# Will this change to a Trainium2 kernel pass its check?

The kernel runs 3 model parts in a row (internvit, dcn, santa) on the 8 cores of one Trainium2 chip. It is written with Tile and Bass and kept as a source tree under src/, which a build step joins into one file. The check builds it, runs it in the instruction-level simulator with the race detector on, and compares the outputs with a reference. The source before the change passes.

## The change

~~~diff
--- a/src/dcn/plan.py
+++ b/src/dcn/plan.py
@@ -3,12 +3,12 @@
 def buffers():
     return [
         Buf("dcn_bc0p1", [128, 2], F32, "load", "dcn_first"),
-        Buf("dcn_xT", [128, 8, 8, 64], BF16, "iv_up0", "dcn_first"),
+        Buf("dcn_xT", [128, 8, 8, 64], BF16, "iv_proj1", "dcn_first"),
         Buf("dcn_own", [128, 2, 8, 64], BF16, "dcn_first", "dcn_first"),
         Buf("dcn_hid1", [128, 2, 8, 64], BF16, "dcn_first", "dcn_deep3"),
-        Buf("dcn_hid1r", [128, 8, 2, 64], BF16, "iv_up0", "dcn_deep2"),
+        Buf("dcn_hid1r", [128, 8, 2, 64], BF16, "iv_proj1", "dcn_deep2"),
         Buf("dcn_x1", [128, 2, 8, 64], BF16, "dcn_first", "dcn_deep3"),
-        Buf("dcn_x1r", [128, 8, 2, 64], BF16, "iv_up0", "dcn_cross1"),
+        Buf("dcn_x1r", [128, 8, 2, 64], BF16, "iv_proj1", "dcn_cross1"),
         Buf("dcn_hid2", [128, 8, 64], BF16, "dcn_deep2", "dcn_deep3"),
         Buf("dcn_x2", [128, 16, 64], BF16, "dcn_cross1", "dcn_join"),
         Buf("dcn_c", [128, 16, 64], BF16, "dcn_cross1", "sa_norm"),
--- a/src/internvit/front.py
+++ b/src/internvit/front.py
@@ -24,32 +24,33 @@
     pairs = norm_in.turn_rows(env, turns)
     qkv.values(env, 0, mms)
     norm_in.spread(env, 1, pairs)
-    units.early_maxima()
     qkv.keys_queries(env, 1, mms)
-    qkv.values(env, 1, mms)
-    return units, mms
-def vectors(env, ring):
-    for page in (0, 1):
-        env.vectors.turn(page, ring)
-    proj.scaled_biases(env)
-    fold.bias(env, ring)
-    fold.gain(env)
-    for half in (0, 1):
-        proj.residual(env, half, ring)
+    units.early_maxima(0)
+    qkv.values(env, 1, mms, lambda: units.early_maxima(1))
+    return units
 def attention(env, units):
     sb = env.sb
     env.stream.enter("iv_attend0", 8)
     units.late_maxima()
-    first = Project(env, 0, units.row)
-    steps = {11: first.project, 12: first.center, 13: first.send}
+    first = Project(env, 0, units.plain)
+    steps = {
+        9: [
+            lambda: env.exchange.scatter(sb["iv_mixr0"][:], sb["iv_mixT"][:, 0]),
+            lambda: env.vectors.turn(0, units.plain),
+            lambda: env.vectors.turn(1, units.plain),
+        ],
+        10: [lambda: proj.scaled_biases(env), lambda: proj.residual(env, 0, units.plain)],
+        11: [lambda: fold.bias(env, units.plain), lambda: fold.gain(env), first.project],
+        12: [first.center],
+        13: [first.send],
+        14: [lambda: proj.residual(env, 1, units.plain)],
+    }
     for k in range(16):
         if k % 4 == 0 and k:
             env.stream.enter(f"iv_attend{k // 4}")
         units.slot(k)
-        if k == 8:
-            env.exchange.scatter(sb["iv_mixr0"][:], sb["iv_mixT"][:, 0])
-        if k in steps:
-            steps[k]()
+        for step in steps.get(k, []):
+            step()
     units.finish()
     env.exchange.scatter(sb["iv_mixr1"][:], sb["iv_mixT"][:, 1])
 
--- a/src/internvit/plan.py
+++ b/src/internvit/plan.py
@@ -17,11 +17,11 @@
         Buf("iv_early", [128, 18], F32, "load", "iv_norm"),
         Buf("iv_v", [128, 8, 256], BF16, "load", "iv_attend3"),
         Buf("iv_mixT", [128, 2, 8, 64], BF16, "iv_attend0", "iv_down0"),
-        Buf("iv_own", [64, 2, 1024], BF16, "load", "iv_norm"),
+        Buf("iv_own", [64, 2, 1024], BF16, "load", "iv_attend3"),
         Buf("iv_lsb_a", [128, 8], F32, "load", "iv_proj1"),
         Buf("iv_lsb_m", [128, 8], F32, "load", "iv_proj1"),
-        Buf("iv_bm", [128, 8], BF16, "iv_norm", "iv_norm"),
-        Buf("iv_bup", [128, 4], F32, "iv_norm", "iv_up1"),
+        Buf("iv_bm", [128, 8], BF16, "iv_attend2", "iv_proj0"),
+        Buf("iv_bup", [128, 4], F32, "iv_attend2", "iv_up1"),
     ]
     out += [Buf(f"iv_tops{u}", [128, 4, 2], F32, "load", "iv_attend3") for u in range(4)]
     out += [Buf(f"iv_x{t}", [128, 1024], BF16, "load", "iv_norm") for t in range(8)]
@@ -36,8 +36,8 @@
     proj, up, down, finish = (("iv_proj0", "iv_proj1"), ("iv_up0", "iv_up1"), ("iv_down0", "iv_down1"), ("iv_finish0", "sa_norm"))
     normed = ("iv_attend3", "iv_down0")
     out += halves("iv_mixr", [128, 8, 64], BF16, ("load", "load"), proj)
-    out += halves("iv_xb", [128, 8, 64], F32, ("iv_norm", "iv_norm"), normed)
-    out += halves("iv_xbb", [128, 8, 64], F32, ("iv_norm", "iv_norm"), normed)
+    out += halves("iv_xb", [128, 8, 64], F32, ("iv_attend2", "iv_attend2"), normed)
+    out += halves("iv_xbb", [128, 8, 64], F32, ("iv_attend2", "iv_attend2"), normed)
     out += halves("iv_x1", [128, 8, 64], BF16, proj, normed)
     out += halves("iv_x1b", [128, 8, 64], F32, proj, finish)
     out += halves("iv_c", [128, 8, 64], BF16, proj, normed)
@@ -45,10 +45,10 @@
     out += halves("iv_tmp", [128, 8, 64], F32, proj, finish)
     out += halves("iv_inv_m", [128, 2, 64], F32, proj, normed)
     out += halves("iv_h2", [128, 8, 64], BF16, proj, down)
-    out += halves("iv_h2all", [128, 8, 8, 64], BF16, ("load", "iv_up0"), up)
+    out += halves("iv_h2all", [128, 8, 8, 64], BF16, ("load", "iv_proj1"), up)
     out += halves("iv_hid", [128, 4, 512], BF16, up, down)
     out += halves("iv_part", [128, 8, 8, 64], BF16, down, ("iv_down1", "dcn_cross1"))
-    out += halves("iv_recv", [128, 8, 512], BF16, ("iv_up0", "iv_up0"), finish)
+    out += halves("iv_recv", [128, 8, 512], BF16, ("iv_proj1", "iv_proj1"), finish)
     out += halves("iv_yT", [128, 8, 64], BF16, finish, ("sa_norm", "sa_norm"))
     out += halves("iv_rows", [64, 1024], BF16, ("sa_norm", "sa_norm"), ("sa_finish", "sa_finish"))
     return out
--- a/src/internvit/qkv.py
+++ b/src/internvit/qkv.py
@@ -21,12 +21,14 @@
         for h in (0, 1):
             rows = slice(64 * h, 64 * h + 64)
             evac.biased(nc, "dve" if h else "act", sb[f"iv_{name}{h}"][0:64, tokens], ps[rows, :], bias[rows, :])
-def values(env, half, ring):
+def values(env, half, ring, between=None):
     nc, sb = env.nc, env.sb
     ps = ring.next([128, 4, 128])
     for i in range(4):
         t = 4 * half + i
         accumulate(nc, ps[:, i, :], [(sb["iv_hT"][:, c, t * 128 : (t + 1) * 128], sb["iv_wv"][:, c, :]) for c in range(CHUNKS)])
+        if between and i == 1:
+            between()
     out = sb["iv_v"][:, 4 * half : 4 * half + 4, :].rearrange("p t (g e) -> p t g e", e=64)
     for h in (0, 1):
         bias = repeat(sb["iv_bv"][:, 64 * h : 64 * h + 64], 1, 4)
--- a/src/internvit/scores.py
+++ b/src/internvit/scores.py
@@ -2,27 +2,28 @@
 from src.common.tokens import CUTS, pick
 from src.internvit.config import SCALE
 UNITS = [(0, 0), (0, 1), (1, 0), (1, 1)]
-AHEAD = 6
+AHEAD = 7
 class Attention:
     def __init__(self, env):
         self.env, self.nc, self.sb = env, env.nc, env.sb
-        self.plain, self.shifted = env.banks.ring(0, 1), env.banks.ring(2, 4)
-        self.mixed, self.row = env.banks.ring(6), env.banks.ring(7)
-        self.scores, self.acc = {}, {}
+        self.plain, self.shifted, self.mixed = env.banks.ring(0, 1), env.banks.ring(2, 4), env.banks.ring(6, 7)
+        self.scores, self.acc, self.rows = {}, {}, {}
     def row_maxima(self, u, i, b):
         half, h = UNITS[u]
         q, k, t = self.sb[f"iv_q{h}"], self.sb[f"iv_k{h}"], 4 * half + i
         ps = self.plain.next([128, 512])
         self.nc.tensor.matmul(ps[:], q[:, t * 128 : (t + 1) * 128], k[:, b * 512 : (b + 1) * 512], start=True, stop=True)
         softmax.row_max(self.nc, self.sb[f"iv_tops{u}"][:, i, b : b + 1], ps[:])
+    def least(self, u):
+        softmax.minus_max(self.nc, self.sb[f"iv_max{UNITS[u][1]}"][:, :, 64:65], self.sb[f"iv_tops{u}"][:])
+    def turn_maxima(self, u):
+        ps = self.rows[u] = self.plain.next([65, 4, 128])
+        for i in range(4):
+            self.nc.tensor.matmul(ps[:, i, :], self.sb[f"iv_max{UNITS[u][1]}"][:, i, :], self.env.consts.identity[:], start=True, stop=True)
     def shift(self, u):
         half, h = UNITS[u]
-        nc, top = self.nc, self.sb[f"iv_max{h}"]
-        softmax.minus_max(nc, top[:, :, 64:65], self.sb[f"iv_tops{u}"][:])
-        ps = self.row.next([65, 4, 128])
-        for i in range(4):
-            nc.tensor.matmul(ps[:, i, :], top[:, i, :], self.env.consts.identity[:], start=True, stop=True)
-        nc.scalar.copy(self.sb[f"iv_q{h}"][64:65, half * 512 : (half + 1) * 512], ps[64:65].rearrange("p i n -> p (i n)"))
+        ps = self.rows.pop(u)
+        self.nc.scalar.copy(self.sb[f"iv_q{h}"][64:65, half * 512 : (half + 1) * 512], ps[64:65].rearrange("p i n -> p (i n)"))
     def shifted_scores(self, slot):
         u, pair = divmod(slot, 4)
         half, h = UNITS[u]
@@ -51,19 +52,27 @@
         for first, n, row in CUTS[half]:
             out = self.sb["iv_mixT"][mine, half, :, first : first + n]
             self.nc.vector.tensor_mul(out, pick(acc[mine, :], half, first, n, row), pick(inv[mine, 0, :], half, first, n, row))
-    def early_maxima(self):
-        for u in (0, 1):
-            for i in range(4):
-                self.row_maxima(u, i, 0)
+    def early_maxima(self, u):
+        for i in range(4):
+            self.row_maxima(u, i, 0)
     def late_maxima(self):
         for i in range(4):
             self.row_maxima(0, i, 1)
+        self.least(0)
+        self.row_maxima(1, 0, 1)
+        self.turn_maxima(0)
         self.shift(0)
-        for i in range(2):
+        for i in (1, 2):
             self.row_maxima(1, i, 1)
         self.shifted_scores(0)
     def slot(self, k):
         self.weights(k)
+        if k % 4 == 2 and k < 14:
+            self.shift(k // 4 + 1)
+        if k % 4 == 1 and k > 4:
+            self.divide(k // 4 - 1)
+        if k % 4 == 1 and k < 13:
+            self.least(k // 4 + 1)
         if k < 15:
             self.shifted_scores(k + 1)
         u, i = divmod(k + AHEAD, 4)
@@ -72,10 +81,8 @@
                 self.row_maxima(u, i, b)
         if k:
             self.gather_values(k - 1)
-        if i == 0 and 1 <= u - 1 < 4:
-            self.shift(u - 1)
-        if k and k % 4 == 0:
-            self.divide(k // 4 - 1)
+        if k % 4 == 1 and k < 13:
+            self.turn_maxima(k // 4 + 1)
     def finish(self):
         self.gather_values(15)
         self.divide(3)
--- a/src/schedule.py
+++ b/src/schedule.py
@@ -22,7 +22,7 @@
 from src.santa import norm as sa_norm
 from src.santa import plan as sa_plan
 from src.santa import weights as sa_weights
-STAGES = ["load", "iv_norm", "iv_attend0", "iv_attend1", "iv_attend2", "iv_proj0", "iv_attend3", "iv_up0", "iv_proj1", "iv_down0"]
+STAGES = ["load", "iv_norm", "iv_attend0", "iv_attend1", "iv_attend2", "iv_proj0", "iv_attend3", "iv_proj1", "iv_up0", "iv_down0"]
 STAGES += ["iv_up1", "iv_finish0", "iv_down1", "dcn_first", "dcn_deep2", "dcn_cross1", "dcn_deep3", "dcn_join"]
 STAGES += ["sa_norm", "sa_up", "sa_down", "sa_finish"]
 LAYOUT = {"y0_0": (64, 1024), "y0_1": (64, 1024), "y1": (64, 2048), "y2": (24, 2048)}
@@ -40,11 +40,8 @@
         stack.enter_context(tc.manual_schedule(engines={ENG.PE, ENG.Activation, ENG.DVE}))
         setup(env)
         with env.exchange.open([sb["iv_mixr0"][:], sb["iv_mixr1"][:], sb["iv_h2all0"][:]], 3, "first"):
-            units, ring = front.keys_and_values(env)
-            front.vectors(env, ring)
-            dcn_first.bias_plus_one(env)
+            units = front.keys_and_values(env)
             front.attention(env, units)
-        env.stream.enter("iv_up0")
         landing = [sb[n][:] for n in ("iv_h2all1", "iv_recv0", "iv_recv1", "dcn_xT", "dcn_hid1r", "dcn_x1r")]
         with env.exchange.open(landing, 6, "second"):
             perceptron(env)
@@ -70,15 +67,17 @@
 def perceptron(env):
     ring, small = env.banks.ring(0, 1, 2, 3, 4, 5), env.banks.ring(6, 7)
     second = front.Project(env, 1, small)
-    mlp.up(env, 0, ring, (0, 1))
     second.project()
+    env.stream.enter("iv_up0", 4)
+    mlp.up(env, 0, ring, (0,))
+    second.center()
+    mlp.up(env, 0, ring, (1,))
+    second.send()
     mlp.up(env, 0, ring, (2, 3))
-    second.center()
     env.stream.enter("iv_down0")
-    mlp.down(env, 0, ring, range(2))
-    second.send()
-    mlp.down(env, 0, ring, range(2, 8))
+    mlp.down(env, 0, ring)
     send_part(env, 0)
+    dcn_first.bias_plus_one(env)
     env.stream.enter("iv_up1")
     mlp.up(env, 1, ring)
     env.stream.enter("iv_finish0")
~~~

## Review

The change moves iv_own, iv_bm, iv_bup, iv_xb and several landing tiles to other stages, gives bank 7 to the mixed ring, and reorders the attention loop. What does src/internvit/scores.py hold before the change?

~~~text
$ cat -n src/internvit/scores.py | sed -n '1,80p'
1	from src.common import softmax
2	from src.common.tokens import CUTS, pick
3	from src.internvit.config import SCALE
4	UNITS = [(0, 0), (0, 1), (1, 0), (1, 1)]
5	AHEAD = 6
6	class Attention:
7	    def __init__(self, env):
8	        self.env, self.nc, self.sb = env, env.nc, env.sb
9	        self.plain, self.shifted = env.banks.ring(0, 1), env.banks.ring(2, 4)
10	        self.mixed, self.row = env.banks.ring(6), env.banks.ring(7)
11	        self.scores, self.acc = {}, {}
12	    def row_maxima(self, u, i, b):
13	        half, h = UNITS[u]
14	        q, k, t = self.sb[f"iv_q{h}"], self.sb[f"iv_k{h}"], 4 * half + i
15	        ps = self.plain.next([128, 512])
16	        self.nc.tensor.matmul(ps[:], q[:, t * 128 : (t + 1) * 128], k[:, b * 512 : (b + 1) * 512], start=True, stop=True)
17	        softmax.row_max(self.nc, self.sb[f"iv_tops{u}"][:, i, b : b + 1], ps[:])
18	    def shift(self, u):
19	        half, h = UNITS[u]
20	        nc, top = self.nc, self.sb[f"iv_max{h}"]
21	        softmax.minus_max(nc, top[:, :, 64:65], self.sb[f"iv_tops{u}"][:])
22	        ps = self.row.next([65, 4, 128])
23	        for i in range(4):
24	            nc.tensor.matmul(ps[:, i, :], top[:, i, :], self.env.consts.identity[:], start=True, stop=True)
25	        nc.scalar.copy(self.sb[f"iv_q{h}"][64:65, half * 512 : (half + 1) * 512], ps[64:65].rearrange("p i n -> p (i n)"))
26	    def shifted_scores(self, slot):
27	        u, pair = divmod(slot, 4)
28	        half, h = UNITS[u]
29	        ps = self.scores[slot] = self.shifted.next([128, 2, 512])
30	        for j in (0, 1):
31	            t = 2 * pair + j
32	            lhsT, rhs = self.sb[f"iv_k{h}"][:, t * 128 : (t + 1) * 128], self.sb[f"iv_q{h}"][:, half * 512 : (half + 1) * 512]
33	            self.nc.tensor.matmul(ps[:, j, :], lhsT, rhs, start=True, stop=True)
34	    def weights(self, slot):
35	        u, pair = divmod(slot, 4)
36	        pt = self.sb[f"iv_pt{UNITS[u][1]}"]
37	        softmax.weights(self.env, pt[:, 2 * pair : 2 * pair + 2, :], self.scores.pop(slot)[:], SCALE)
38	    def gather_values(self, slot):
39	        u, pair = divmod(slot, 4)
40	        h = UNITS[u][1]
41	        if pair == 0:
42	            self.acc[u] = self.mixed.next([128, 512])
43	        for t in (2 * pair, 2 * pair + 1):
44	            lhsT = self.sb["iv_v"][:, t, 128 * h : 128 * h + 128]
45	            self.nc.tensor.matmul(self.acc[u][:], lhsT, self.sb[f"iv_pt{h}"][:, t, :], start=t == 0, stop=t == 7)
46	    def divide(self, u):
47	        half, h = UNITS[u]
48	        acc, inv = self.acc.pop(u), self.sb[f"iv_inv{h}"]
49	        mine, sums = slice(64 * h, 64 * h + 64), slice(64 - 64 * h, 128 - 64 * h)
50	        softmax.inverse(self.env, inv[mine, 0, :], acc[sums, :], inv[mine, 1, :])
51	        for first, n, row in CUTS[half]:
52	            out = self.sb["iv_mixT"][mine, half, :, first : first + n]
53	            self.nc.vector.tensor_mul(out, pick(acc[mine, :], half, first, n, row), pick(inv[mine, 0, :], half, first, n, row))
54	    def early_maxima(self):
55	        for u in (0, 1):
56	            for i in range(4):
57	                self.row_maxima(u, i, 0)
58	    def late_maxima(self):
59	        for i in range(4):
60	            self.row_maxima(0, i, 1)
61	        self.shift(0)
62	        for i in range(2):
63	            self.row_maxima(1, i, 1)
64	        self.shifted_scores(0)
65	    def slot(self, k):
66	        self.weights(k)
67	        if k < 15:
68	            self.shifted_scores(k + 1)
69	        u, i = divmod(k + AHEAD, 4)
70	        if u < 4:
71	            for b in (0, 1) if u > 1 else (1,):
72	                self.row_maxima(u, i, b)
73	        if k:
74	            self.gather_values(k - 1)
75	        if i == 0 and 1 <= u - 1 < 4:
76	            self.shift(u - 1)
77	        if k and k % 4 == 0:
78	            self.divide(k // 4 - 1)
79	    def finish(self):
80	        self.gather_values(15)
~~~

The file shows units and rings; in the new order turn_maxima(3) takes a plain bank at the end of slot 9 and shift(3) reads it at slot 10, with both vector turns between. Where are rings and banks defined, and who takes from them?

~~~text
$ grep -rnE 'def ring|def next|\.next\(|banks\.|class (Banks|Ring)|\.ring\(' src
src/internvit/proj.py:13:    ps = ring.next([128, CHUNKS, OWN], BF16)
src/internvit/proj.py:20:    ps = ring.next([128, CHUNKS, OWN])
src/internvit/proj.py:30:        self.columns = ColumnNorm(env, x1, ring.next([128, 2, OWN]), inv, c, sq, EPS)
src/internvit/norm_in.py:21:    pairs = [ring.next([128, 2, 512], BF16) for _ in range(CHUNKS // 2)]
src/internvit/mlp.py:8:        ps = ring.next([128, 512])
src/internvit/mlp.py:15:        ps = ring.next([128, 8, 64])
src/internvit/front.py:17:    turns, mms = env.banks.ring(2, 3, 4, 5), env.banks.ring(6, 7)
src/internvit/fold.py:6:    ps = ring.next([128, 4])
src/internvit/finish.py:8:    ps = ring.next([128, 512])
src/internvit/finish.py:15:    ps = ring.next([OWN, CHUNKS, 128], BF16)
src/internvit/scores.py:9:        self.plain, self.shifted = env.banks.ring(0, 1), env.banks.ring(2, 4)
src/internvit/scores.py:10:        self.mixed, self.row = env.banks.ring(6), env.banks.ring(7)
src/internvit/scores.py:15:        ps = self.plain.next([128, 512])
src/internvit/scores.py:22:        ps = self.row.next([65, 4, 128])
src/internvit/scores.py:29:        ps = self.scores[slot] = self.shifted.next([128, 2, 512])
src/internvit/scores.py:42:            self.acc[u] = self.mixed.next([128, 512])
src/internvit/qkv.py:17:        ps = ring.next([128, 512])
src/internvit/qkv.py:26:    ps = ring.next([128, 4, 128])
src/schedule.py:71:    ring, small = env.banks.ring(0, 1, 2, 3, 4, 5), env.banks.ring(6, 7)
src/schedule.py:92:    ring = env.banks.ring(0, 1, 2, 3, 4, 5)
src/schedule.py:104:    ring, small = env.banks.ring(0, 1, 2, 3, 4, 5), env.banks.ring(6, 7)
src/schedule.py:114:    ring, small = env.banks.ring(0, 1, 2, 3, 4, 5), env.banks.ring(6, 7)
src/dcn/first.py:16:    ps = ring.next([128, 8, 64])
src/dcn/output.py:7:        ps = ring.next([OWN, 8, 128], BF16)
src/dcn/rest.py:13:    ps = ring.next([128, 8, OWN])
src/dcn/rest.py:21:        ps = ring.next([128, 8, OWN])
src/dcn/rest.py:28:    columns = ColumnNorm(env, x2, small.next([128, 2, OWN]), inv, c, sq, EPS)
src/dcn/rest.py:38:        ps = ring.next([128, 8, OWN])
src/common/banks.py:3:class Banks:
src/common/banks.py:14:    def ring(self, *ids):
src/common/banks.py:16:class Ring:
src/common/banks.py:19:    def next(self, shape, dtype=F32):
src/common/banks.py:22:        return self.banks.take(bank, shape, dtype)
src/common/vectors.py:23:        ps = ring.next([P, P], BF16)
src/common/exchange.py:13:    def next_sem(self):
src/santa/norm.py:8:    columns = ColumnNorm(env, tokens(env), ring.next([128, 2, OWN]), inv, c, sq, EPS, group=16)
src/santa/mlp.py:7:        ps = ring.next([128, 8, OWN])
src/santa/mlp.py:13:        ps = ring.next([128, 2, 8, OWN])
src/santa/finish.py:8:    ps = ring.next([128, CHUNKS, OWN])
src/santa/finish.py:18:        ps = ring.next([OWN, 8, 128], BF16)
~~~

src/internvit/front.py runs units.slot(k) and then the step, and the ring users are listed. How does src/common/banks.py reuse a bank?

~~~text
$ cat -n src/common/banks.py | sed -n '1,40p'
1	from src.common.kinds import F32, size_of
2	BANK_BYTES = 2048
3	class Banks:
4	    def __init__(self, pool):
5	        self.pool = pool
6	        self.count = 0
7	    def take(self, bank, shape, dtype=F32):
8	        n = size_of(dtype)
9	        for d in shape[1:]:
10	            n *= d
11	        self.count += 1
12	        tag = f"bank{bank}x{-(-n // BANK_BYTES)}"
13	        return self.pool.tile(list(shape), dtype, name=f"{tag}_{self.count}", tag=tag, offset=bank * BANK_BYTES)
14	    def ring(self, *ids):
15	        return Ring(self, ids)
16	class Ring:
17	    def __init__(self, banks, ids):
18	        self.banks, self.ids, self.turn = banks, ids, 0
19	    def next(self, shape, dtype=F32):
20	        bank = self.ids[self.turn % len(self.ids)]
21	        self.turn += 1
22	        return self.banks.take(bank, shape, dtype)
~~~

The grep placed a ring.next at src/common/vectors.py line 23. How many banks does one call of turn take, and who reads them on which engine?

~~~text
$ cat -n src/common/vectors.py | sed -n '1,60p'
1	from src.common.arena import Buf
2	from src.common.kinds import BF16, F32, P, repeat
3	PAGES = 2
4	def buffers(first, last):
5	    out = []
6	    for i in range(PAGES):
7	        out += [Buf(f"vec_rows{i}", [P, P], BF16, first, last), Buf(f"vec_cols{i}", [P, P], F32, first, last)]
8	    return out
9	class Vectors:
10	    def __init__(self, env):
11	        self.env, self.at, self.used = env, {}, [0] * PAGES
12	        for i in range(PAGES):
13	            env.nc.vector.memset(env.sb[f"vec_rows{i}"][:], 0.0)
14	    def load(self, page, name, ap, queue):
15	        n, start = ap.shape[0] // P, self.used[page]
16	        rows = self.env.sb[f"vec_rows{page}"][start : start + n, :]
17	        queue.dma_start(out=rows, in_=ap.rearrange("(c p) -> c p", p=P))
18	        self.at[name] = (page, start, n)
19	        self.used[page] += n
20	        assert self.used[page] <= P
21	    def turn(self, page, ring):
22	        env = self.env
23	        ps = ring.next([P, P], BF16)
24	        env.nc.tensor.transpose(ps[:], env.sb[f"vec_rows{page}"][:], env.consts.identity[:])
25	        env.nc.vector.tensor_copy(env.sb[f"vec_cols{page}"][:], ps[:])
26	    def cols(self, name):
27	        page, start, n = self.at[name]
28	        return self.env.sb[f"vec_cols{page}"][:, start : start + n]
29	    def col(self, name, c=0):
30	        return self.cols(name)[:, c : c + 1]
31	    def spread(self, name, width):
32	        return repeat(self.cols(name), 2, width)
33	    def bias_pair(self, name, c, width):
34	        page, start, _ = self.at[name]
35	        one = self.env.consts.identity[:, start + c : start + c + 1]
36	        return self.env.sb[f"vec_rows{page}"][:], one.broadcast_to([P, width])
~~~

The grep placed ring.next calls at src/internvit/proj.py lines 13, 20 and 30. Which tiles do residual, project and Norm use there, and on which engines?

~~~text
$ cat -n src/internvit/proj.py | sed -n '1,60p'
1	from src.common.kinds import BF16, repeat
2	from src.common.matmul import accumulate
3	from src.common.norms import ColumnNorm
4	from src.common.tokens import OWN
5	from src.common.transpose import turn
6	from src.internvit.config import CHUNKS, EPS
7	def scaled_biases(env):
8	    nc, sb, vec = env.nc, env.sb, env.vectors
9	    nc.vector.tensor_mul(sb["iv_lsb_a"][:], vec.cols("internvit_ls_a"), vec.cols("internvit_b_o"))
10	    nc.vector.tensor_mul(sb["iv_lsb_m"][:], vec.cols("internvit_ls_m"), vec.cols("internvit_b_down"))
11	def residual(env, half, ring):
12	    nc, sb = env.nc, env.sb
13	    ps = ring.next([128, CHUNKS, OWN], BF16)
14	    for c in range(CHUNKS):
15	        turn(env, ps[:, c, :], sb["iv_own"][:, half, c * 128 : (c + 1) * 128])
16	    nc.vector.tensor_add(sb[f"iv_xb{half}"][:], ps[:], repeat(sb["iv_lsb_a"][:], 2, OWN))
17	    nc.gpsimd.tensor_add(sb[f"iv_xbb{half}"][:], sb[f"iv_xb{half}"][:], repeat(sb["iv_lsb_m"][:], 2, OWN))
18	def project(env, half, ring):
19	    nc, sb, vec = env.nc, env.sb, env.vectors
20	    ps = ring.next([128, CHUNKS, OWN])
21	    for m in range(CHUNKS):
22	        accumulate(nc, ps[:, m, :], [(env.stream.chunk("iv_wo", r)[:, m * 128 : (m + 1) * 128], sb[f"iv_mixr{half}"][:, r, :]) for r in range(8)])
23	    tmp = sb[f"iv_tmp{half}"]
24	    nc.vector.tensor_mul(tmp[:], ps[:], vec.spread("internvit_ls_a", OWN))
25	    nc.vector.tensor_add(sb[f"iv_x1{half}"][:], tmp[:], sb[f"iv_xb{half}"][:])
26	    nc.gpsimd.tensor_add(sb[f"iv_x1b{half}"][:], tmp[:], sb[f"iv_xbb{half}"][:])
27	class Norm:
28	    def __init__(self, env, half, ring):
29	        x1, c, sq, inv, self.h2 = (env.sb[f"iv_{n}{half}"][:] for n in ("x1", "c", "sq", "inv_m", "h2"))
30	        self.columns = ColumnNorm(env, x1, ring.next([128, 2, OWN]), inv, c, sq, EPS)
31	    def center(self):
32	        self.columns.mean()
33	        self.columns.squares()
34	    def scale(self):
35	        self.columns.variance()
36	        self.columns.scale(self.h2)
~~~

The schedule is known from the diff only so far. In which order do setup, front and perceptron run in src/schedule.py, and where are the streams and exchanges opened?

~~~text
$ cat -n src/schedule.py | sed -n '20,99p'
20	from src.santa import finish as sa_finish
21	from src.santa import mlp as sa_mlp
22	from src.santa import norm as sa_norm
23	from src.santa import plan as sa_plan
24	from src.santa import weights as sa_weights
25	STAGES = ["load", "iv_norm", "iv_attend0", "iv_attend1", "iv_attend2", "iv_proj0", "iv_attend3", "iv_up0", "iv_proj1", "iv_down0"]
26	STAGES += ["iv_up1", "iv_finish0", "iv_down1", "dcn_first", "dcn_deep2", "dcn_cross1", "dcn_deep3", "dcn_join"]
27	STAGES += ["sa_norm", "sa_up", "sa_down", "sa_finish"]
28	LAYOUT = {"y0_0": (64, 1024), "y0_1": (64, 1024), "y1": (64, 2048), "y2": (24, 2048)}
29	def run(tc, ins, outs):
30	    with ExitStack() as stack:
31	        pool = stack.enter_context(tc.tile_pool(name="arena", bufs=1))
32	        psum = stack.enter_context(tc.tile_pool(name="banks", bufs=1, space=PSUM))
33	        weights = iv_weights.weights(ins) + dcn_weights.weights(ins) + sa_weights.weights(ins)
34	        bufs = consts.buffers(STAGES[0], STAGES[-1]) + vectors.buffers(STAGES[0], STAGES[-1])
35	        bufs += iv_plan.buffers() + dcn_plan.buffers() + sa_plan.buffers()
36	        bufs += [b for w in weights for b in w.buffers()]
37	        env = Env(tc, ins, outs, Arena(pool, STAGES, bufs), Banks(psum), LAYOUT)
38	        env.stream.add(iv_weights.first_loads(ins), weights)
39	        sb = env.sb
40	        stack.enter_context(tc.manual_schedule(engines={ENG.PE, ENG.Activation, ENG.DVE}))
41	        setup(env)
42	        with env.exchange.open([sb["iv_mixr0"][:], sb["iv_mixr1"][:], sb["iv_h2all0"][:]], 3, "first"):
43	            units, ring = front.keys_and_values(env)
44	            front.vectors(env, ring)
45	            dcn_first.bias_plus_one(env)
46	            front.attention(env, units)
47	        env.stream.enter("iv_up0")
48	        landing = [sb[n][:] for n in ("iv_h2all1", "iv_recv0", "iv_recv1", "dcn_xT", "dcn_hid1r", "dcn_x1r")]
49	        with env.exchange.open(landing, 6, "second"):
50	            perceptron(env)
51	            dcn_columns(env)
52	        env.stream.enter("dcn_deep2")
53	        with env.exchange.open([sb["sa_hall"][:], sb["sa_recv"][:]] + env.outputs.landing("y0_0", "y0_1", "y1", "y2"), 6, "third"):
54	            santa(env, *dcn_tokens(env))
55	def setup(env):
56	    env.tables.use(LN_EXP)
57	    env.stream.enter("load", 8)
58	    iv_weights.early_columns(env)
59	    qkv.prepare(env)
60	    for page, prefix, names in (
61	        (0, "internvit", iv_config.VECTORS),
62	        (0, "dcn", dcn_config.VECTORS),
63	        (1, "dcn", dcn_config.MORE_VECTORS),
64	        (1, "santa", sa_config.VECTORS),
65	    ):
66	        for v in names:
67	            env.vectors.load(page, f"{prefix}_{v}", env.ins[f"{prefix}_{v}"][:], env.nc.gpsimd)
68	    iv_weights.own_rows(env)
69	    env.stream.enter("iv_norm", 8)
70	def perceptron(env):
71	    ring, small = env.banks.ring(0, 1, 2, 3, 4, 5), env.banks.ring(6, 7)
72	    second = front.Project(env, 1, small)
73	    mlp.up(env, 0, ring, (0, 1))
74	    second.project()
75	    mlp.up(env, 0, ring, (2, 3))
76	    second.center()
77	    env.stream.enter("iv_down0")
78	    mlp.down(env, 0, ring, range(2))
79	    second.send()
80	    mlp.down(env, 0, ring, range(2, 8))
81	    send_part(env, 0)
82	    env.stream.enter("iv_up1")
83	    mlp.up(env, 1, ring)
84	    env.stream.enter("iv_finish0")
85	    finish.total(env, 0, small)
86	    env.exchange.gather(env.sb["dcn_xT"][:], env.sb["iv_yT0"][:], "R p c t -> S p R c t")
87	    env.stream.enter("iv_down1")
88	    mlp.down(env, 1, ring)
89	def send_part(env, half):
90	    env.exchange.scatter(env.sb[f"iv_recv{half}"][:], env.sb[f"iv_part{half}"][:].rearrange("p s n t -> p s (n t)"))
91	def dcn_columns(env):
92	    ring = env.banks.ring(0, 1, 2, 3, 4, 5)
93	    sb = env.sb
94	    env.stream.enter("dcn_first")
95	    dcn_first.fold(env, "dcn_wd1")
96	    dcn_first.fold(env, "dcn_wc0")
97	    dcn_first.own_columns(env)
98	    dcn_first.deep(env, ring)
99	    env.exchange.scatter(sb["dcn_hid1r"][:], sb["dcn_hid1"][:], "R p j S t -> S p R j t")
~~~

The diff changes the lifetimes of several buffers by stage name. What is the complete list in src/internvit/plan.py?

~~~text
$ cat -n src/internvit/plan.py | sed -n '1,60p'
1	from src.common.arena import Buf
2	from src.common.kinds import BF16, F32
3	def halves(name, shape, dtype, first, last):
4	    return [Buf(f"{name}{b}", shape, dtype, first[b], last[b]) for b in (0, 1)]
5	def buffers():
6	    out = [
7	        Buf("iv_h", [128, 4, 1024], BF16, "iv_norm", "iv_norm"),
8	        Buf("iv_stats", [128, 8, 2, 6], F32, "iv_norm", "iv_norm"),
9	        Buf("iv_mv", [128, 8, 2], F32, "iv_norm", "iv_norm"),
10	        Buf("iv_rstd", [128, 8, 2], F32, "iv_norm", "iv_norm"),
11	        Buf("iv_hT", [128, 8, 1024], BF16, "iv_norm", "iv_norm"),
12	        Buf("iv_wq", [128, 8, 128], BF16, "load", "iv_norm"),
13	        Buf("iv_wk", [128, 8, 128], BF16, "load", "iv_norm"),
14	        Buf("iv_wv", [128, 8, 128], BF16, "load", "iv_norm"),
15	        Buf("iv_bv", [128, 128], BF16, "load", "iv_norm"),
16	        Buf("iv_early_raw", [128, 18], BF16, "load", "iv_norm"),
17	        Buf("iv_early", [128, 18], F32, "load", "iv_norm"),
18	        Buf("iv_v", [128, 8, 256], BF16, "load", "iv_attend3"),
19	        Buf("iv_mixT", [128, 2, 8, 64], BF16, "iv_attend0", "iv_down0"),
20	        Buf("iv_own", [64, 2, 1024], BF16, "load", "iv_norm"),
21	        Buf("iv_lsb_a", [128, 8], F32, "load", "iv_proj1"),
22	        Buf("iv_lsb_m", [128, 8], F32, "load", "iv_proj1"),
23	        Buf("iv_bm", [128, 8], BF16, "iv_norm", "iv_norm"),
24	        Buf("iv_bup", [128, 4], F32, "iv_norm", "iv_up1"),
25	    ]
26	    out += [Buf(f"iv_tops{u}", [128, 4, 2], F32, "load", "iv_attend3") for u in range(4)]
27	    out += [Buf(f"iv_x{t}", [128, 1024], BF16, "load", "iv_norm") for t in range(8)]
28	    for h in (0, 1):
29	        out += [
30	            Buf(f"iv_q{h}", [128, 1024], BF16, "load", "iv_attend3"),
31	            Buf(f"iv_k{h}", [128, 1024], BF16, "load", "iv_attend3"),
32	            Buf(f"iv_pt{h}", [128, 8, 512], BF16, "iv_attend0", "iv_attend3"),
33	            Buf(f"iv_max{h}", [128, 4, 65], BF16, "load", "iv_attend3"),
34	            Buf(f"iv_inv{h}", [128, 2, 512], F32, "iv_attend0", "iv_attend3"),
35	        ]
36	    proj, up, down, finish = (("iv_proj0", "iv_proj1"), ("iv_up0", "iv_up1"), ("iv_down0", "iv_down1"), ("iv_finish0", "sa_norm"))
37	    normed = ("iv_attend3", "iv_down0")
38	    out += halves("iv_mixr", [128, 8, 64], BF16, ("load", "load"), proj)
39	    out += halves("iv_xb", [128, 8, 64], F32, ("iv_norm", "iv_norm"), normed)
40	    out += halves("iv_xbb", [128, 8, 64], F32, ("iv_norm", "iv_norm"), normed)
41	    out += halves("iv_x1", [128, 8, 64], BF16, proj, normed)
42	    out += halves("iv_x1b", [128, 8, 64], F32, proj, finish)
43	    out += halves("iv_c", [128, 8, 64], BF16, proj, normed)
44	    out += halves("iv_sq", [128, 8, 64], BF16, proj, normed)
45	    out += halves("iv_tmp", [128, 8, 64], F32, proj, finish)
46	    out += halves("iv_inv_m", [128, 2, 64], F32, proj, normed)
47	    out += halves("iv_h2", [128, 8, 64], BF16, proj, down)
48	    out += halves("iv_h2all", [128, 8, 8, 64], BF16, ("load", "iv_up0"), up)
49	    out += halves("iv_hid", [128, 4, 512], BF16, up, down)
50	    out += halves("iv_part", [128, 8, 8, 64], BF16, down, ("iv_down1", "dcn_cross1"))
51	    out += halves("iv_recv", [128, 8, 512], BF16, ("iv_up0", "iv_up0"), finish)
52	    out += halves("iv_yT", [128, 8, 64], BF16, finish, ("sa_norm", "sa_norm"))
53	    out += halves("iv_rows", [64, 1024], BF16, ("sa_norm", "sa_norm"), ("sa_finish", "sa_finish"))
54	    return out
~~~

Banks.take asks the bufs=1 pool for a tile with the bank's tag; Vectors.turn takes one bank, read by nc.vector. turn(1), the second of the two turns after turn_maxima(3), reaches its bank again before shift(3). The question on a reused tag under bufs=1 is open. Which pages of docs/ explain slot release in a tile pool, its deadlock and access after release?

~~~text
$ grep -rnE '[Dd]eadlock|release|after.*(freed|released)|rotat' docs
(library or docs, not printed)
~~~

The Buf spans pass through src/common/arena.py. How does it place the buffers, and does overlap depend on stage order alone?

~~~text
$ cat -n src/common/arena.py | sed -n '1,60p'
1	from src.common.kinds import size_of
2	ALIGN = 64
3	LIMIT = 207 * 1024
4	class Buf:
5	    def __init__(self, name, shape, dtype, first, last, need=None):
6	        self.name, self.shape, self.dtype, self.first, self.last, self.need = name, list(shape), dtype, first, last, need
7	    def bytes(self):
8	        n = size_of(self.dtype)
9	        for d in self.shape[1:]:
10	            n *= d
11	        return -(-n // ALIGN) * ALIGN
12	class Plan:
13	    def __init__(self, bufs, stages):
14	        self.at = {s: i for i, s in enumerate(stages)}
15	        self.stages = stages
16	        self.placed = []
17	        self.offset, self.born = {}, {}
18	        fixed = [b for b in bufs if b.first is not None]
19	        for b in sorted(fixed, key=lambda b: (-b.bytes(), self.at[b.first], b.name)):
20	            assert self.put(b, self.at[b.first]), f"arena: no room for {b.name}"
21	        for b in bufs:
22	            if b.first is None:
23	                assert any(self.put(b, s) for s in range(self.at[b.need] + 1)), f"arena: no room for weight {b.name}"
24	    def put(self, b, born):
25	        last = self.at[b.last]
26	        assert born <= last, b.name
27	        busy = sorted((o, o + n) for o, n, lo, hi in self.placed if lo <= last and born <= hi)
28	        spot = 0
29	        for start, end in busy:
30	            if spot + b.bytes() <= start:
31	                break
32	            spot = max(spot, end)
33	        if spot + b.bytes() > LIMIT:
34	            return False
35	        self.placed.append((spot, b.bytes(), born, last))
36	        self.offset[b.name], self.born[b.name] = spot, self.stages[born]
37	        return True
38	    def peak(self):
39	        return max(o + n for o, n, _, _ in self.placed)
40	class Arena:
41	    def __init__(self, pool, stages, bufs):
42	        self.pool = pool
43	        self.bufs = {b.name: b for b in bufs}
44	        assert len(self.bufs) == len(bufs), "two buffers of one name"
45	        self.plan = Plan(bufs, stages)
46	        self.tiles = {}
47	    def __getitem__(self, name):
48	        if name not in self.tiles:
49	            b = self.bufs[name]
50	            self.tiles[name] = self.pool.tile(b.shape, b.dtype, name=name, tag=name, offset=self.plan.offset[name])
51	        return self.tiles[name]
~~~

The docs grep pointed to docs/trainium-docs/programming-models/02-tile.md at 36, 62 and 69 to 93. What do those lines say on one tile laid over the bytes of another?

~~~text
$ cat -n docs/trainium-docs/programming-models/02-tile.md | sed -n '28,86p'
(library or docs, not printed)
~~~

For tiles placed with offset=, as the banks are, the page holds back a first write until the last use of the tiles written before on the same bytes; turn(1) on PE waits for shift(3) on Activation. Activation's order ahead of shift(3) matters for the bank wait. What do weights, row_max, minus_max and inverse in src/common/softmax.py run, and on which engines?

~~~text
$ cat -n src/common/softmax.py | sed -n '1,50p'
1	from src.common.kinds import ACT, ALU, AX
2	from src.common.tables import LN_EXP
3	def row_max(nc, out, scores):
4	    nc.vector.tensor_reduce(out, scores, AX.X, ALU.max)
5	def minus_max(nc, out, parts):
6	    nc.vector.tensor_reduce(out, parts, AX.X, ALU.max, negate=True)
7	def weights(env, out, shifted, scale):
8	    env.tables.use(LN_EXP)
9	    env.nc.scalar.activation(out, shifted, ACT.Exp, scale=scale)
10	def inverse(env, out, sums, scratch):
11	    nc = env.nc
12	    env.tables.use(LN_EXP)
13	    nc.scalar.activation(scratch, sums, ACT.Ln)
14	    nc.scalar.activation(out, scratch, ACT.Exp, scale=-1.0)
~~~

How long does ColumnNorm in src/common/norms.py hold its bank, taken from plain at step 11?

~~~text
$ cat -n src/common/norms.py | sed -n '1,60p'
1	from src.common.kinds import ACT, ALU, BF16, repeat
2	from src.common.tables import LN_EXP
3	def row_stats(nc, stats, mv, x, width=512):
4	    n = x.shape[-1] // width
5	    for j in range(n):
6	        nc.vector.bn_stats(stats[:, j, :], x[:, j * width : (j + 1) * width])
7	    nc.vector.bn_aggr(mv, stats.rearrange("p a b -> p (a b)"))
8	def rstd(env, out, var, eps, scratch):
9	    nc = env.nc
10	    env.tables.use(LN_EXP)
11	    nc.scalar.activation(scratch, var, ACT.Ln, bias=env.consts.eps_for(eps))
12	    nc.scalar.activation(out, scratch, ACT.Exp, scale=-0.5)
13	def center_scale(nc, out, x, mean, inv):
14	    nc.vector.tensor_scalar(out, x, mean, inv, ALU.subtract, ALU.mult)
15	class ColumnNorm:
16	    def __init__(self, env, x, ps, inv, center, square, eps, group=8):
17	        self.env, self.nc, self.x, self.ps, self.inv, self.eps = env, env.nc, x, ps, inv, eps
18	        self.center, self.square = center, square
19	        self.chunks = x.shape[1]
20	        self.groups = [slice(g, g + group) for g in range(0, self.chunks, group)]
21	        self.weights = env.consts.mean[self.chunks * 128][:]
22	    def _mean(self, i, x, chunks):
23	        for c in range(chunks.start, chunks.stop):
24	            self.nc.tensor.matmul(self.ps[:, i, :], self.weights, x[:, c, :], start=c == 0, stop=c == self.chunks - 1)
25	    def mean(self):
26	        for g in self.groups:
27	            self._mean(0, self.x, g)
28	    def squares(self):
29	        for g in self.groups:
30	            mean = repeat(self.ps[:, 0, :], 1, g.stop - g.start)
31	            self.nc.vector.tensor_sub(self.center[:, g, :], self.x[:, g, :], mean)
32	            self.nc.scalar.activation(self.square[:, g, :], self.center[:, g, :], ACT.Square)
33	    def variance(self):
34	        for g in self.groups:
35	            self._mean(1, self.square, g)
36	        rstd(self.env, self.inv[:, 0, :], self.ps[:, 1, :], self.eps, self.inv[:, 1, :])
37	    def gain(self, gain):
38	        for g in self.groups:
39	            self.nc.vector.tensor_mul(self.center[:, g, :], self.center[:, g, :], gain[:, g, :])
40	    def scale(self, out, tokens=slice(None)):
41	        inv = repeat(self.inv[:, 0, tokens], 1, self.chunks)
42	        self.nc.vector.tensor_mul(out, self.center[:, :, tokens], inv)
~~~

ColumnNorm reads its PSUM tile until variance in send, slot 13; the next plain take, residual(1) at slot 14, falls on the other bank. The scheduler's code for fixed offsets and the exact arena offsets were not read. Does the changed kernel complete the check with correct outputs?

## Verdict

1. The change shares banks 0 and 1 between row maxima, turned maxima, vectors, residual, fold and Project 0, gives bank 7 to mixed, and shifts stages.
2. Main risk: turn_maxima(3) at slot 9 takes plain bank X, turn(0) takes Y, and turn(1) takes X before shift(3) is traced at slot 10. For tiles placed with offset=, the Tile page makes a first write wait for the last use of the tiles written before on the same bytes. PE then waits for Activation's copy, behind weights(10), whose scores PE issued in slot 9 ahead of the turns (scores.py, vectors.py 24). No cycle is found; the scheduler's own code was not read.
3. Later takes alternate: residual(0) Y, fold.bias X, project Y, Norm X until slot 13, residual(1) Y.
4. Maxima: unit 1 ends in slot 0, unit 2 in slot 4, unit 3 in slot 8; least runs in slots 1, 5, 9 and shift in 2, 6, 10, before scores 4, 8, 12.
5. mixed alternates 6 and 7; divide(0) and divide(1) precede the gather of pair 0 of the unit after next.
6. Spans: iv_own reaches attend3, iv_bm and iv_bup start at attend2, the landings of the second exchange start at iv_proj1, and the entries follow STAGES. The arena offsets were not computed.
7. Result: passes.

Forecast: passes.

## The check

~~~text
tile_stack_internvit_dcn_santa.py: 43 modules, 1173 lines
Relative error of output 0 in the simulator: 3.241e-03
Relative error of output 1 in the simulator: 5.237e-03
Relative error of output 2 in the simulator: 5.907e-03
1 passed
~~~

## What the pass rests on

The kernel as changed passed, with errors up to 5.907e-03. One order it relies on: least(1) in slot 1 needs every partial maximum of unit 1. What comes out when the maxima run one slot later?

AHEAD = 7 puts the last row_maxima of units 1, 2 and 3 into slots 0, 4 and 8, one slot before least reduces iv_tops in slots 1, 5 and 9. With AHEAD = 6 the last token tile of unit 1 is handled in slot 1, after least(1) in the same slot. least(1) then reads iv_tops1[:, 3, 1] before row_max has written it. Both run on nc.vector, and src/schedule.py lists DVE in manual_schedule, so the read should meet unwritten bytes.

~~~diff
--- a/src/internvit/scores.py
+++ b/src/internvit/scores.py
@@ -2,7 +2,7 @@
 from src.common.tokens import CUTS, pick
 from src.internvit.config import SCALE
 UNITS = [(0, 0), (0, 1), (1, 0), (1, 1)]
-AHEAD = 7
+AHEAD = 6
 class Attention:
     def __init__(self, env):
         self.env, self.nc, self.sb = env, env.nc, env.sb
~~~

Likely a bad read: the build should succeed, and the simulator should stop at minus_max in src/common/softmax.py, the nc.vector.tensor_reduce over iv_tops1, with a report of uninitialized memory.

~~~text
tile_stack_internvit_dcn_santa.py: 43 modules, 1173 lines
E   concourse.bass_interp.WorkerFailure: Worker process crashed during simulation: 1 (exit code 1), 2 (exit code 1), 3 (exit code 1), 4 (exit code 1), 5 (exit code 1), 6 (exit code 1), 7 (exit code 1), 8 (exit code 1)
E   Worker 1 raised RuntimeError: Attempt to read data for sbuf tensor iv_tops1_676 (id: 96) accessed memory that's partially uninitialized [len(self.mem_ids) = 198]
E   caused by RuntimeError: in instruction I-745: OpDebugInfo(OpDebugInfoData { op_name: None, tensorizer_id: None, filename: Some("tile_stack_internvit_dcn_santa.py"), lineno: Some(556), bass_funcname: Some("common_softmax__minus_max"), kernel_name: Some("test_tile_stack_internvit_dcn_santa:timed_kernel"), 
E   (The other workers' errors are in this exception's `raised`, and on stderr.)
1 failed
~~~

## Why

In src/internvit/scores.py, AHEAD = 7 places the last row_maxima of units 1, 2 and 3 in slots 0, 4 and 8, and least reduces their iv_tops tiles in slots 1, 5 and 9. The changed kernel passed. With AHEAD = 6 as the one alteration, least(1) came before the last row_maxima of unit 1, and the run failed: worker 1 reported partially uninitialized memory of iv_tops1 in minus_max. That isolates the margin for unit 1, not for units 2 and 3. No printed run isolates the bank shared by turn_maxima(3) and turn(1), or the moved stages.

To carry away: where minus_max over iv_tops1 was traced after the last row_max of unit 1, the kernel passed, and where it was traced before, the read failed.

Read before the verdict: src/internvit/scores.py:1-80, src/common/banks.py:1-40, src/common/vectors.py:1-60, src/internvit/proj.py:1-60, src/schedule.py:20-99, src/internvit/plan.py:1-60, src/common/arena.py:1-60, docs/trainium-docs/programming-models/02-tile.md:28-86, src/common/softmax.py:1-50, src/common/norms.py:1-60.
